# Will this change to a Trainium2 kernel pass its check?

The kernel runs 3 model parts in a row (bertl, mixerl, mpt1b) on the 8 cores of one Trainium2 chip. It is written with Tile and Bass and kept as a source tree under src/, which a build step joins into one file. The check builds it, runs it in the instruction-level simulator with the race detector on, and compares the outputs with a reference. The source before the change passes.

## The change

~~~diff
--- a/src/bertl/plan.py
+++ b/src/bertl/plan.py
@@ -10,7 +10,7 @@
     "wd": (59392, (128, 4, 1024), BF, 0, 4),
     "recvA": (86016, (128, 8, 96), BF, 0, 1),
     "recvB": (87552, (128, 8, 64), BF, 0, 1),
-    "y0B": (86016, (64, 1024), BF, 4, 4),
+    "y0B": (86016, (64, 1024), BF, 4, 5),
     "allxA0": (88576, (128, 8, 8, 48), BF, 0, 2),
     "allxA1": (94720, (128, 8, 8, 48), BF, 0, 2),
     "allxB": (100864, (128, 8, 8, 64), BF, 1, 3),
--- a/src/common/exchange.py
+++ b/src/common/exchange.py
@@ -10,13 +10,13 @@
     def __exit__(self, *exc):
         assert exc[0] or self.n == len(self.cc.sems), (self.name, self.n)
         return self.guard.__exit__(*exc)
-    def _send(self, out, in_, **word):
+    def _send(self, out, in_, hold, **word):
         sem = self.cc.sems[self.n]
         self.n += 1
         inc = self.cc.remote_dma_broadcast_einops(out, in_, remote_sem=sem, **word)
-        self.cc.wait_inc(sem, inc, acquire=[out])
-    def scatter(self, out, in_, pattern, **sizes):
-        self._send(out, in_, rearrange=pattern, sizes=sizes or None)
-    def gather(self, out, in_, pattern, **sizes):
-        self._send(out, in_, repeat=pattern, sizes=sizes or None)
+        self.cc.wait_inc(sem, inc, acquire=[out], block_collective=hold)
+    def scatter(self, out, in_, pattern, hold=False, **sizes):
+        self._send(out, in_, hold, rearrange=pattern, sizes=sizes or None)
+    def gather(self, out, in_, pattern, hold=False, **sizes):
+        self._send(out, in_, hold, repeat=pattern, sizes=sizes or None)
 
--- a/src/schedule.py
+++ b/src/schedule.py
@@ -63,28 +63,31 @@
         rows.out_proj(k, "B")
         rows.flip(k, "A")
         for c in range(2):
-            link.gather(a[f"allxA{c}"][:], a["x1TA"][:, c], "R p k t -> S p R k t")
+            link.gather(a[f"allxA{c}"][:], a["x1TA"][:, c], "R p k t -> S p R k t", hold=c == 0)
 def second_link(k):
     a = k.a
     with Link(k, "tokens", 9, [a["allxB"][:], *(a[f"rp{j}"][:] for j in range(6)), a["ht"][:], a["ot"][:]]) as link:
         rows.first_norm(k, "B")
         for m in range(4):
             up(k, "wu", "allxA0", "hidA0", m, "bertl")
+            if m == 2:
+                k.stream.use(stream.HEAD)
+                k.stream.gate()
+                mpt1b_loads.up(k)
         rows.flip(k, "B")
         link.gather(a["allxB"][:], a["x1TB"][:], "R p k t -> S p R k t")
         consts.columns(k, "vecs1", "cols1", 5)
         rows.keep(k, "A")
-        k.stream.gate()
-        mpt1b_loads.up(k)
         for j in range(3):
             mlp.down(k, a["wd"], a["hidA0"], j, a[f"part{j}"])
             send_part(k, link, f"rp{j}", f"part{j}")
         for m in range(4):
             up(k, "wu", "allxA1", "hidA1", m, "bertl")
-        rows.add_up(k, "A", [0, 1, 2], residual=True)
         for j in range(3, 6):
             mlp.down(k, a["wd"], a["hidA1"], j - 3, a[f"part{j}"])
             send_part(k, link, f"rp{j}", f"part{j}")
+            if j == 4:
+                rows.add_up(k, "A", [0, 1, 2], residual=True)
         rows.keep(k, "B")
         up(k, "wu", "allxB", "hidB", 0, "bertl")
         rows.add_up(k, "A", [3, 4])
@@ -105,10 +108,10 @@
 def third_link(k):
     a = k.a
     outs = [a[n][:] for n in ("alln0", "alln1", *(f"mrp{j}" for j in range(6)), *(f"rp{j}" for j in range(6, 10)))]
-    with Link(k, "channels", 14, [*outs, k.every[0][0:768, :], k.every[0][768:1280, :]]) as link:
+    with Link(k, "channels", 13, [*outs, k.every[0][0:768, :]]) as link:
         channels.flip(k)
         for c in range(2):
-            link.gather(a[f"alln{c}"][:], a["n1T"][:, c], "R p k t -> S p R k t")
+            link.gather(a[f"alln{c}"][:], a["n1T"][:, c], "R p k t -> S p R k t", hold=True)
         channels.keep(k)
         mlp.down(k, a["wd"], a["hidB"], 3, a["part9"])
         for j in range(6, 10):
@@ -117,32 +120,32 @@
         for c in range(2):
             for m in range(4):
                 up(k, "cwu", f"alln{c}", f"mhid{c}", m, "mixerl")
-            if c == 0:
-                k.stream.gate()
-                mpt1b_loads.down(k)
-                copy_out(k, 0, range(6))
+                if (c, m) == (0, 3):
+                    k.stream.gate()
+                    mpt1b_loads.down(k)
             for j in range(3 * c, 3 * c + 3):
                 mlp.down(k, a["cwd"], a[f"mhid{c}"], j % 3, a[f"mpart{j}"])
                 send_part(k, link, f"mrp{j}", f"mpart{j}")
                 if j == 0:
                     rows.add_up(k, "B", [6, 7, 8, 9])
                     rows.second_norm(k, "B")
-                    rows_out(k, link, 0, 6, 10, a["y0B"][:])
-                if j == 3:
-                    copy_out(k, 0, range(6, 10))
         channels.finish(k, 0)
         mpt1b_rows.norm(k)
 def fourth_link(k):
     a = k.a
-    every = [k.every[1][:, :], *(p[:, :] for p in k.pieces)]
-    with Link(k, "mpt", 18, [a[n][:] for n in ("palln", *(f"prp{i}" for i in range(8)))] + every) as link:
+    every = [k.every[0][768:1280, :], k.every[1][:, :], *(p[:, :] for p in k.pieces)]
+    with Link(k, "mpt", 19, [a[n][:] for n in ("palln", *(f"prp{i}" for i in range(8)))] + every) as link:
         mpt1b_rows.flip(k)
-        link.gather(a["palln"][:], a["pnT"][:], "R p k t -> S p R k t")
+        link.gather(a["palln"][:], a["pnT"][:], "R p k t -> S p R k t", hold=True)
         channels.finish(k, 1)
+        rows_out(k, link, 0, 6, 10, a["y0B"][:])
         rows_out(k, link, 1, 0, 6, a["y1"][:])
         for m in range(8):
             mlp.up(k, a[f"pwu{m // 4}"], a["phT"], a["phid"], m, None, 0, wm=m % 4, feed=None if m else mpt1b_rows.gains)
-        copy_out(k, 1, range(6))
+            if m == 1:
+                k.stream.gate()
+                copy_out(k, 0, range(10))
+                copy_out(k, 1, range(6))
         for i, (g, n) in enumerate(PIECES):
             mlp.down(k, a[f"pwd{n}"], a["phid"], g, a[f"ppart{i}"])
             link.scatter(a[f"prp{i}"][:], a[f"ppart{i}"][:], "R (S x) n -> S (R x) n", S=8)
~~~

## Review

The diff moves k.stream.gate() and the mpt1b_loads calls inside src/schedule.py, changes two Link counts and stretches y0B to phase 5. Which order of links, loads and gates does src/schedule.py set around those hunks before the change?

~~~text
$ cat -n src/schedule.py | sed -n '1,80p'
1	from src.bertl import rows
2	from src.bertl.attention import attention
3	from src.bertl import config as bertl
4	from src.bertl import loads as bertl_loads
5	from src.bertl import plan as bertl_plan
6	from src.common import consts, mlp, plan, stream
7	from src.common.arena import Arena, plan_of
8	from src.common.ctx import BF, Ctx
9	from src.common.exchange import Link
10	from src.common.section import Sems
11	from src.common.warm import warm
12	from src.mixerl import channels, tokens
13	from src.mixerl import config as mixerl
14	from src.mixerl import loads as mixerl_loads
15	from src.mixerl import plan as mixerl_plan
16	from src.mpt1b import loads as mpt1b_loads
17	from src.mpt1b import plan as mpt1b_plan
18	from src.mpt1b import rows as mpt1b_rows
19	from src.mpt1b.config import LAG, PIECES
20	def run(tc, ins, outs):
21	    k = Ctx(tc, ins, outs)
22	    k.a = Arena(tc.nc, plan_of([plan.PLAN, bertl_plan.PLAN, mixerl_plan.PLAN, mpt1b_plan.PLAN]))
23	    k.sems, k.stream = Sems(tc), stream.Stream(k)
24	    k.every = [tc.nc.dram_tensor(f"every{i}", list(o.shape), BF) for i, o in enumerate(outs[:2])]
25	    k.pieces = [tc.nc.dram_tensor(f"piece{i}", [128, 512], BF) for i in range(len(PIECES))]
26	    with tc.manual_schedule():
27	        tc.nc.scalar.preload_act_table_set("natural_log_exp_and_others")
28	        bertl_loads.head(k)
29	        consts.matrices(k)
30	        warm(k, 12, 3)
31	        k.pid = tc.nc.sync.partition_id()
32	        bertl_loads.own_rows(k)
33	        k.stream.use(stream.BODY)
34	        bertl_loads.rest(k)
35	        bertl_loads.vectors(k, "vecs1", mixerl.VECS)
36	        mixerl_loads.weights(k)
37	        first_link(k)
38	        second_link(k)
39	        third_link(k)
40	        fourth_link(k)
41	def up(k, w, x, hid, m, layer):
42	    cols, col = ("cols0", bertl.COL["b_up"]) if layer == "bertl" else ("cols1", mixerl.COL["b_c0up"])
43	    mlp.up(k, k.a[w], k.a[x], k.a[hid], m, k.a[cols], col)
44	def send_part(k, link, dst, src):
45	    link.scatter(k.a[dst][:], k.a[src][:], "R (S q) n -> S (R q) n", S=8)
46	def rows_out(k, link, i, first, last, src):
47	    dst = k.every[i][128 * first : 128 * last, :].rearrange("(j r q) c -> j r q c", r=8, q=16)
48	    link.gather(dst, src, "R (j q) c -> S j R q c", q=16)
49	def copy_out(k, i, tiles):
50	    for j in tiles:
51	        k.nc.sync.dma_start(out=k.outs[i][128 * j : 128 * j + 128, :], in_=k.every[i][128 * j : 128 * j + 128, :])
52	def first_link(k):
53	    a = k.a
54	    with Link(k, "attention", 4, [a[n][:] for n in ("recvA", "recvB", "allxA0", "allxA1")]) as link:
55	        rows.residual(k)
56	        rows.biases(k)
57	        attention(k)
58	        link.scatter(a["recvA"][:], a["mixA"][:], "R p S t -> S p R t")
59	        k.nc.scalar.preload_act_table_set("gelu_apprx_tanh_and_others")
60	        link.scatter(a["recvB"][:], a["mixB"][:], "R p S t -> S p R t")
61	        rows.out_proj(k, "A")
62	        rows.first_norm(k, "A")
63	        rows.out_proj(k, "B")
64	        rows.flip(k, "A")
65	        for c in range(2):
66	            link.gather(a[f"allxA{c}"][:], a["x1TA"][:, c], "R p k t -> S p R k t")
67	def second_link(k):
68	    a = k.a
69	    with Link(k, "tokens", 9, [a["allxB"][:], *(a[f"rp{j}"][:] for j in range(6)), a["ht"][:], a["ot"][:]]) as link:
70	        rows.first_norm(k, "B")
71	        for m in range(4):
72	            up(k, "wu", "allxA0", "hidA0", m, "bertl")
73	        rows.flip(k, "B")
74	        link.gather(a["allxB"][:], a["x1TB"][:], "R p k t -> S p R k t")
75	        consts.columns(k, "vecs1", "cols1", 5)
76	        rows.keep(k, "A")
77	        k.stream.gate()
78	        mpt1b_loads.up(k)
79	        for j in range(3):
80	            mlp.down(k, a["wd"], a["hidA0"], j, a[f"part{j}"])
~~~

Lines 33-40 put the stream on BODY and run four links; lines 77-78 gate and call mpt1b_loads.up after the allxB gather. From the same hunks of src/schedule.py: what is the old order in the second half, and which writes to y0B and every[0] sit in which link?

~~~text
$ cat -n src/schedule.py | sed -n '80,159p'
80	            mlp.down(k, a["wd"], a["hidA0"], j, a[f"part{j}"])
81	            send_part(k, link, f"rp{j}", f"part{j}")
82	        for m in range(4):
83	            up(k, "wu", "allxA1", "hidA1", m, "bertl")
84	        rows.add_up(k, "A", [0, 1, 2], residual=True)
85	        for j in range(3, 6):
86	            mlp.down(k, a["wd"], a["hidA1"], j - 3, a[f"part{j}"])
87	            send_part(k, link, f"rp{j}", f"part{j}")
88	        rows.keep(k, "B")
89	        up(k, "wu", "allxB", "hidB", 0, "bertl")
90	        rows.add_up(k, "A", [3, 4])
91	        up(k, "wu", "allxB", "hidB", 1, "bertl")
92	        rows.add_up(k, "A", [5])
93	        rows.second_norm(k, "A")
94	        tokens.norm(k)
95	        link.scatter(a["ht"][:], a["h"][:], "R (j q) (S c) -> S (R q) j c", S=8, q=16)
96	        for m in range(2, 4):
97	            up(k, "wu", "allxB", "hidB", m, "bertl")
98	        for j in (6, 7):
99	            mlp.down(k, a["wd"], a["hidB"], j - 6, a[f"part{j}"])
100	        tokens.up(k)
101	        tokens.down(k)
102	        link.scatter(a["ot"][:], a["o2"][:], "R (S q) j c -> S (j q) (R c)", S=8, q=16)
103	        mlp.down(k, a["wd"], a["hidB"], 2, a["part8"])
104	        channels.norm(k)
105	def third_link(k):
106	    a = k.a
107	    outs = [a[n][:] for n in ("alln0", "alln1", *(f"mrp{j}" for j in range(6)), *(f"rp{j}" for j in range(6, 10)))]
108	    with Link(k, "channels", 14, [*outs, k.every[0][0:768, :], k.every[0][768:1280, :]]) as link:
109	        channels.flip(k)
110	        for c in range(2):
111	            link.gather(a[f"alln{c}"][:], a["n1T"][:, c], "R p k t -> S p R k t")
112	        channels.keep(k)
113	        mlp.down(k, a["wd"], a["hidB"], 3, a["part9"])
114	        for j in range(6, 10):
115	            send_part(k, link, f"rp{j}", f"part{j}")
116	        rows_out(k, link, 0, 0, 6, a["y0A"][:])
117	        for c in range(2):
118	            for m in range(4):
119	                up(k, "cwu", f"alln{c}", f"mhid{c}", m, "mixerl")
120	            if c == 0:
121	                k.stream.gate()
122	                mpt1b_loads.down(k)
123	                copy_out(k, 0, range(6))
124	            for j in range(3 * c, 3 * c + 3):
125	                mlp.down(k, a["cwd"], a[f"mhid{c}"], j % 3, a[f"mpart{j}"])
126	                send_part(k, link, f"mrp{j}", f"mpart{j}")
127	                if j == 0:
128	                    rows.add_up(k, "B", [6, 7, 8, 9])
129	                    rows.second_norm(k, "B")
130	                    rows_out(k, link, 0, 6, 10, a["y0B"][:])
131	                if j == 3:
132	                    copy_out(k, 0, range(6, 10))
133	        channels.finish(k, 0)
134	        mpt1b_rows.norm(k)
135	def fourth_link(k):
136	    a = k.a
137	    every = [k.every[1][:, :], *(p[:, :] for p in k.pieces)]
138	    with Link(k, "mpt", 18, [a[n][:] for n in ("palln", *(f"prp{i}" for i in range(8)))] + every) as link:
139	        mpt1b_rows.flip(k)
140	        link.gather(a["palln"][:], a["pnT"][:], "R p k t -> S p R k t")
141	        channels.finish(k, 1)
142	        rows_out(k, link, 1, 0, 6, a["y1"][:])
143	        for m in range(8):
144	            mlp.up(k, a[f"pwu{m // 4}"], a["phT"], a["phid"], m, None, 0, wm=m % 4, feed=None if m else mpt1b_rows.gains)
145	        copy_out(k, 1, range(6))
146	        for i, (g, n) in enumerate(PIECES):
147	            mlp.down(k, a[f"pwd{n}"], a["phid"], g, a[f"ppart{i}"])
148	            link.scatter(a[f"prp{i}"][:], a[f"ppart{i}"][:], "R (S x) n -> S (R x) n", S=8)
149	            if i >= LAG:
150	                finish_piece(k, link, i - LAG)
151	        for i in range(len(PIECES) - LAG, len(PIECES)):
152	            finish_piece(k, link, i)
153	def finish_piece(k, link, i):
154	    g, n = PIECES[i]
155	    mpt1b_rows.finish(k, i)
156	    link.gather(k.pieces[i][:, :].rearrange("(j r q) c -> j r q c", r=8, q=8), k.a[f"y2_{i}"][:], "R (j q) c -> S j R q c", q=8)
157	    k.nc.sync.dma_start(out=k.outs[2][128 * g : 128 * g + 128, 512 * n : 512 * n + 512], in_=k.pieces[i][:, :])
~~~

The diff calls k.stream.use(stream.HEAD) and k.stream.gate(), and line 6 of src/schedule.py imports stream from src.common. In src/common/stream.py, what do HEAD, BODY, use and gate do, and on which semaphores or engines?

~~~text
$ cat -n src/common/stream.py | sed -n '1,60p'
1	HEAD, BODY = 12, 4
2	class Stream:
3	    def __init__(self, k):
4	        self.k, self.n, self.ring = k, 0, None
5	        self.rings = {n: [k.tc.alloc_semaphore(f"load{n}_{i}") for i in range(n)] for n in (HEAD, BODY)}
6	        self.turns = {HEAD: 0, BODY: 0}
7	        self.gate_sem, self.gates = k.tc.alloc_semaphore("gate"), 0
8	        self.use(HEAD)
9	    def use(self, ring):
10	        self.ring = ring
11	    def gate(self):
12	        k = self.k
13	        with k.tc.tile_critical(name="gate", done={}):
14	            k.nc.tensor.nop().then_inc(self.gate_sem, 1)
15	            self.gates += 1
16	            k.nc.sync.wait_ge(self.gate_sem, self.gates)
17	    def load(self, tensor, parts, queue=None):
18	        k, ring = self.k, self.rings[self.ring]
19	        sem = ring[self.turns[self.ring] % len(ring)]
20	        self.turns[self.ring] += 1
21	        self.n += 1
22	        with k.tc.tile_critical(name=f"load{self.n}", done={(sem, 16 * len(parts)): [tensor[:]]}):
23	            for out, src in parts:
24	                (queue or k.nc.sync).dma_start(out=out, in_=src).then_inc(sem, 16)
25	    def weight(self, tensor, src, c0=0):
26	        k, ring = self.k, self.rings[self.ring]
27	        kt, m = tensor.shape[1], tensor.shape[2]
28	        rows = src[:, c0 : c0 + m].rearrange("(k p) m -> p k m", p=128)
29	        step, at, counts = max(1, 1024 // m), self.turns[self.ring], [0] * len(ring)
30	        self.n += 1
31	        done = {}
32	        with k.tc.tile_critical(name=f"load{self.n}", done=done):
33	            for n, i in enumerate(range(0, kt, step)):
34	                r = (at + n) % len(ring)
35	                if counts[r]:
36	                    k.nc.sync.wait_ge(ring[r], counts[r])
37	                k.nc.sync.dma_start(out=tensor[:, i : i + step, :], in_=rows[:, i : i + step, :]).then_inc(ring[r], 16)
38	                counts[r] += 16
39	            done.update({(ring[r], c): [tensor[:]] for r, c in enumerate(counts) if c})
40	        self.turns[self.ring] = at + n + 1
41	    def row(self, tensor, src):
42	        self.load(tensor, [(tensor[:], src[:].unsqueeze(0).broadcast_to(list(tensor.shape)))])
~~~

stream.py lines 1-16 and 25-40: two rings (12 and 4 semaphores), weight waits on ring counts inside one critical; gate makes sync wait for a tensor nop. The diff's y0B, pwu and palln need places: which offset, shape and phases does each plan line in src/ give?

~~~text
$ grep -rnE '^    "?\w+"?.*\([0-9]+, \([0-9]+, ?[0-9]' src
src/mpt1b/plan.py:3:    "palln": (127488, (128, 8, 8, 32), BF, 4, 5),
src/mpt1b/plan.py:4:    "phT": (88576, (128, 16, 256), BF, 5, 5),
src/mpt1b/plan.py:5:    "phid": (96768, (128, 8, 2, 128), BF, 5, 5),
src/mpt1b/plan.py:6:    "pn": (117248, (96, 1024), BF, 5, 5),
src/mpt1b/plan.py:7:    "pnT": (119296, (128, 8, 32), BF, 5, 5),
src/bertl/plan.py:3:    "part": (4384, (128, 10, 2, 2), F32, 0, 1),
src/bertl/plan.py:4:    "bv": (4544, (128, 128), BF, 0, 0),
src/bertl/plan.py:5:    "wo": (34816, (128, 8, 1024), BF, 0, 1),
src/bertl/plan.py:6:    "hi": (34816, (96, 1024), BF, 2, 3),
src/bertl/plan.py:7:    "lo": (36864, (96, 1024), BF, 2, 3),
src/bertl/plan.py:8:    "hidB": (38912, (128, 4, 4, 128), BF, 3, 4),
src/bertl/plan.py:9:    "wu": (51200, (128, 8, 512), BF, 0, 3),
src/bertl/plan.py:10:    "wd": (59392, (128, 4, 1024), BF, 0, 4),
src/bertl/plan.py:11:    "recvA": (86016, (128, 8, 96), BF, 0, 1),
src/bertl/plan.py:12:    "recvB": (87552, (128, 8, 64), BF, 0, 1),
src/bertl/plan.py:13:    "y0B": (86016, (64, 1024), BF, 4, 4),
src/bertl/plan.py:14:    "allxA0": (88576, (128, 8, 8, 48), BF, 0, 2),
src/bertl/plan.py:15:    "allxA1": (94720, (128, 8, 8, 48), BF, 0, 2),
src/bertl/plan.py:16:    "allxB": (100864, (128, 8, 8, 64), BF, 1, 3),
src/bertl/plan.py:17:    "xT0": (129536, (128, 8, 640), BF, 0, 0),
src/bertl/plan.py:18:    "xT1": (139776, (128, 8, 640), BF, 0, 0),
src/bertl/plan.py:19:    "s": (133632, (128, 1024), F32, 1, 2),
src/bertl/plan.py:20:    "t": (137728, (128, 1024), F32, 1, 4),
src/bertl/plan.py:21:    "s2": (141824, (128, 1024), F32, 1, 4),
src/bertl/plan.py:22:    "x1TA": (145920, (128, 2, 8, 48), BF, 1, 1),
src/bertl/plan.py:23:    "t2": (145920, (128, 1024), F32, 2, 4),
src/bertl/plan.py:24:    "wq": (150016, (128, 8, 128), BF, 0, 0),
src/bertl/plan.py:25:    "wk": (152064, (128, 8, 128), BF, 0, 0),
src/bertl/plan.py:26:    "wv": (154112, (128, 8, 128), BF, 0, 0),
src/bertl/plan.py:27:    "q0": (156160, (128, 1280), BF, 0, 1),
src/bertl/plan.py:28:    "q1": (158720, (128, 1280), BF, 0, 1),
src/bertl/plan.py:29:    "k0": (161280, (128, 1280), BF, 0, 1),
src/bertl/plan.py:30:    "k1": (163840, (128, 1280), BF, 0, 1),
src/bertl/plan.py:31:    "v": (168960, (128, 10, 256), BF, 0, 1),
src/bertl/plan.py:32:    "nm": (174080, (128, 10, 128), BF, 0, 1),
src/bertl/plan.py:33:    "mixA": (176640, (128, 8, 96), BF, 0, 1),
src/bertl/plan.py:34:    "mixB": (178176, (128, 8, 64), BF, 0, 1),
src/bertl/plan.py:35:    "xbA": (183808, (96, 1024), F32, 0, 1),
src/bertl/plan.py:36:    "xbB": (187904, (64, 1024), F32, 0, 1),
src/bertl/plan.py:37:    "xoA": (192000, (96, 1024), BF, 0, 0),
(77 lines in all)
~~~

Lines 77-78 and 121-122 of src/schedule.py, which the diff moves, gate the sync engine and then call mpt1b_loads.up and mpt1b_loads.down, imported from src.mpt1b. Which tensors do these load, and through weight or load?

~~~text
$ cat -n src/mpt1b/loads.py | sed -n '1,30p'
1	def down(k):
2	    for i in range(4):
3	        k.stream.weight(k.a[f"pwd{i}"], k.ins["mpt1b_w_down"], 512 * i)
4	def up(k):
5	    for i in range(2):
6	        k.stream.weight(k.a[f"pwu{i}"], k.ins["mpt1b_w_up"], 512 * i)
~~~

mpt1b/loads.py lines 1-6: six stream.weight loads, pwd0-3 and pwu0-1. The plan list was cut at 40 of 77 lines, with y0B at 86016. Which plan entries, pwu and pwd among them, lie in later phases, 3 to 5, and do any begin inside y0B's 86016-88064?

~~~text
$ grep -rnE '(pw[ud]|ppart|prp|y2_|y0A|y1|alln|mhid|mrp|mpart|cw|"h"|"ht"|"o2"|"ot"|hid|rp\{|part\{|: \((8[0-9]{4})|PLAN|n1T|x1TB).*(\(|=)' src/mpt1b/plan.py
2:PLAN = {
3:    "palln": (127488, (128, 8, 8, 32), BF, 4, 5),
4:    "phT": (88576, (128, 16, 256), BF, 5, 5),
5:    "phid": (96768, (128, 8, 2, 128), BF, 5, 5),
10:    PLAN[f"pwd{_i}"] = (34816 + 8192 * _i, (128, 8, 512), BF, 5, 5)
12:    PLAN[f"pwu{_i}"] = (150016 + 16384 * _i, (128, 16, 512), BF, 2, 5)
14:    PLAN[f"prp{_i}"] = (100864 + 1024 * _i, (128, 512), BF, 5, 5)
15:    PLAN[f"ppart{_i}"] = (109056 + 1024 * _i, (128, 512), BF, 5, 5)
16:    PLAN[f"y2_{_i}"] = (67584 + 1024 * _i, (16, 512), BF, 5, 5)
~~~

From mixerl_plan.PLAN, which line 22 of src/schedule.py passes to plan_of: which tiles does src/mixerl place, at which offsets and in which phases, and does one lie over y0B's bytes 86016 to 88064 (1024 columns of 2 bytes) in phase 5?

~~~text
$ grep -rnE '\(.*, [0-9], [0-9]\)|PLAN' src/mixerl/plan.py
2:PLAN = {
3:    "wtu": (6144, (128, 6, 512), BF, 0, 4),
4:    "wtd": (12288, (128, 4, 768), BF, 0, 4),
5:    "cwu": (18432, (128, 8, 512), BF, 0, 4),
6:    "cwd": (26624, (128, 4, 1024), BF, 0, 4),
7:    "r_gt": (79872, (96, 1024), BF, 0, 4),
8:    "r_bt": (81920, (96, 1024), BF, 0, 4),
9:    "r_bcd": (83968, (96, 1024), BF, 0, 4),
10:    "ht": (4544, (128, 6, 128), BF, 1, 3),
11:    "ot": (194048, (96, 1024), BF, 1, 3),
12:    "x1m": (183808, (96, 1024), F32, 3, 4),
13:    "h": (187904, (96, 1024), BF, 3, 3),
14:    "h1": (189952, (128, 4, 128), BF, 3, 3),
15:    "o2": (190976, (128, 6, 128), BF, 3, 3),
16:    "n1": (196096, (96, 1024), BF, 3, 4),
17:    "n1T": (203264, (128, 2, 8, 48), BF, 3, 4),
18:    "alln0": (88576, (128, 8, 8, 48), BF, 3, 4),
19:    "alln1": (94720, (128, 8, 8, 48), BF, 3, 4),
20:    "mhid0": (109056, (128, 4, 3, 128), BF, 4, 4),
21:    "mhid1": (112128, (128, 4, 3, 128), BF, 4, 4),
22:    "y1": (204800, (96, 1024), BF, 4, 5),
25:    PLAN[f"mpart{_j}"] = (115200 + 2048 * _j, (128, 1024), BF, 4, 4)
26:    PLAN[f"mrp{_j}"] = (_at, (128, 1024), BF, 3, 4)
~~~

The diff passes block_collective=hold to wait_inc in src/common/exchange.py, while Link takes a count of semaphores (9, 14 and 18 before the change). In lib/concourse, where is block_collective defined and what does it affect?

~~~text
$ grep -rnE block_collective lib/concourse
(library or docs, not printed)
~~~

mixerl holds phase-5 y1 at 204800 alone in those lines; mpt1b puts pwu0 at 150016 with phases 2-5 and pwd0 at 34816; block_collective sits in lib/concourse/tile.py lines 607-806 and open_sends.py 656. Which other tiles of src/ live in phase 5, and which with phases past 0 sit at 150016-189999?

~~~text
$ grep -rnE '[0-9], 5\)|x1TB|xoB|PLAN\[|_at|\(1[5-8][0-9]{4}, .*([1-5], [0-5]|0, [2-5])\)|\((8[2-9][0-9]{3}|20[0-9]{4}),' src
src/mpt1b/plan.py:3:    "palln": (127488, (128, 8, 8, 32), BF, 4, 5),
src/mpt1b/plan.py:4:    "phT": (88576, (128, 16, 256), BF, 5, 5),
src/mpt1b/plan.py:5:    "phid": (96768, (128, 8, 2, 128), BF, 5, 5),
src/mpt1b/plan.py:6:    "pn": (117248, (96, 1024), BF, 5, 5),
src/mpt1b/plan.py:7:    "pnT": (119296, (128, 8, 32), BF, 5, 5),
src/mpt1b/plan.py:10:    PLAN[f"pwd{_i}"] = (34816 + 8192 * _i, (128, 8, 512), BF, 5, 5)
src/mpt1b/plan.py:12:    PLAN[f"pwu{_i}"] = (150016 + 16384 * _i, (128, 16, 512), BF, 2, 5)
src/mpt1b/plan.py:14:    PLAN[f"prp{_i}"] = (100864 + 1024 * _i, (128, 512), BF, 5, 5)
src/mpt1b/plan.py:15:    PLAN[f"ppart{_i}"] = (109056 + 1024 * _i, (128, 512), BF, 5, 5)
src/mpt1b/plan.py:16:    PLAN[f"y2_{_i}"] = (67584 + 1024 * _i, (16, 512), BF, 5, 5)
src/bertl/inproj.py:37:            if n in (2, 5):
src/bertl/rows.py:13:        s.ends(m, a["xbA"], a["xbB"], a["xoA"], a["xoB"], a["r_bo"])
src/bertl/plan.py:11:    "recvA": (86016, (128, 8, 96), BF, 0, 1),
src/bertl/plan.py:12:    "recvB": (87552, (128, 8, 64), BF, 0, 1),
src/bertl/plan.py:13:    "y0B": (86016, (64, 1024), BF, 4, 4),
src/bertl/plan.py:14:    "allxA0": (88576, (128, 8, 8, 48), BF, 0, 2),
src/bertl/plan.py:38:    "xoB": (194048, (64, 1024), BF, 0, 0),
src/bertl/plan.py:42:    "x1TB": (202240, (128, 8, 64), BF, 2, 2),
src/bertl/plan.py:43:    "hidA0": (203264, (128, 4, 3, 128), BF, 2, 2),
src/bertl/plan.py:44:    "hidA1": (206336, (128, 4, 3, 128), BF, 2, 2),
src/bertl/plan.py:45:    "y0A": (209408, (96, 1024), BF, 2, 4),
src/bertl/plan.py:48:    PLAN["r_" + _n] = (67584 + 2048 * _i, (96, 1024), BF, 0, 4 if _n in ("gm", "bm") else 2)
src/bertl/plan.py:50:    PLAN[f"p{_i}"] = (109056 + 2048 * _i, (128, 2, 512), BF, 1, 1)
src/bertl/plan.py:51:PLAN["ls"] = (117248, (128, 512), F32, 1, 1)
src/bertl/plan.py:52:PLAN["rec"] = (119296, (128, 512), F32, 1, 1)
src/bertl/plan.py:54:    PLAN[f"x{_j}"] = (109056 + 2048 * _j, (128, 1024), BF, 0, 0)
src/bertl/plan.py:56:    PLAN[f"part{_j}"] = (109056 + 2048 * _j, (128, 1024), BF, 2, 3)
src/bertl/plan.py:57:    PLAN[f"rp{_j}"] = (121344 + 2048 * _j, (128, 1024), BF, 1, 3)
src/bertl/plan.py:59:    PLAN[f"part{6 + _j}"] = (43008 + 2048 * _j, (128, 1024), BF, 3, 4)
src/bertl/plan.py:60:    PLAN[f"rp{6 + _j}"] = (100864 + 2048 * _j, (128, 1024), BF, 4, 4)
src/bertl/loads.py:13:        if j in (3, 4, 5):
src/schedule.py:74:        link.gather(a["allxB"][:], a["x1TB"][:], "R p k t -> S p R k t")
src/common/arena.py:34:            self.placed[name] = self.nc.alloc_sbuf_tensor_at(name, list(shape), dt, offset=BASE + off)
src/common/plan.py:3:    "ident": (0, (128, 128), BF, 0, 5),
src/common/plan.py:4:    "ones": (256, (128, 128), BF, 0, 5),
src/common/plan.py:5:    "selA": (1024, (128, 6, 96), BF, 0, 5),
src/common/plan.py:6:    "selB": (2176, (128, 4, 64), BF, 0, 5),
src/common/plan.py:7:    "s16": (2688, (128, 16), BF, 0, 5),
src/common/plan.py:11:    "cols1": (3424, (128, 46), F32, 0, 5),
src/common/plan.py:14:    PLAN[f"ln{_i}"] = (3616 + 96 * _i, (128, 24), F32, 0, 5)
(50 lines in all)
~~~

Link in the diff uses self.guard and self.cc.sems, and line 23 of src/schedule.py builds Sems, line 22 Arena. In src/common, how many semaphores can a link have (a 19th is now asked for), and how does the arena treat overlapping tiles?

~~~text
$ grep -rnE 'class |[Ss]ems|phase|overlap|assert|guard|alloc|collective|alias|Sems|lo, |plan_of|place' src/common
src/common/section.py:1:class Line:
src/common/section.py:15:class Sems:
src/common/section.py:18:        self.sets = [{n: tc.alloc_semaphore(f"{n}_{i}") for n in names} for i in range(3)]
src/common/section.py:23:class Section:
src/common/section.py:27:        nc, sems = self.k.nc, self.k.sems.take()
src/common/section.py:28:        self.pe = Line(self, nc.tensor, sems["pe"])
src/common/section.py:29:        self.act = Line(self, nc.scalar, sems["act"])
src/common/section.py:30:        self.dve = Line(self, nc.vector, sems["dve"])
src/common/section.py:31:        self.pool = Line(self, nc.gpsimd, sems["pool"])
src/common/section.py:34:        self.guard = self.k.tc.tile_critical(name=self.name, done=self.done)
src/common/section.py:35:        self.guard.__enter__()
src/common/section.py:45:        return self.guard.__exit__(*exc)
src/common/ctx.py:8:class Ctx:
src/common/ctx.py:11:        self.a = self.sems = self.stream = self.pid = self.s = None
src/common/arena.py:5:def plan_of(layers):
src/common/arena.py:9:            assert name not in plan, name
src/common/arena.py:18:        assert off % 32 == 0 and off + size <= SIZE, (name, off, size)
src/common/arena.py:21:    for i, (lo, hi, first, last, name) in enumerate(spans):
src/common/arena.py:25:            assert last < first2 or last2 < first, f"{name} [{lo}, {hi}) and {name2} [{lo2}, {hi2}) share bytes in one phase"
src/common/arena.py:26:class Arena:
src/common/arena.py:29:        self.nc, self.plan, self.placed = nc, plan, {}
src/common/arena.py:30:        self.pairs = [nc.alloc_psum_tensor(f"pair{i}", [128, 2, 512], F32) for i in range(4)]
src/common/arena.py:32:        if name not in self.placed:
src/common/arena.py:34:            self.placed[name] = self.nc.alloc_sbuf_tensor_at(name, list(shape), dt, offset=BASE + off)
src/common/arena.py:35:        return self.placed[name]
src/common/stream.py:2:class Stream:
src/common/stream.py:5:        self.rings = {n: [k.tc.alloc_semaphore(f"load{n}_{i}") for i in range(n)] for n in (HEAD, BODY)}
src/common/stream.py:7:        self.gate_sem, self.gates = k.tc.alloc_semaphore("gate"), 0
src/common/exchange.py:2:class Link:
src/common/exchange.py:5:        self.guard = k.tc.collective(replica_groups=layout.GROUPS, shared_outs=outs, sems=sends)
src/common/exchange.py:7:        self.cc = self.guard.__enter__()
src/common/exchange.py:11:        assert exc[0] or self.n == len(self.cc.sems), (self.name, self.n)
src/common/exchange.py:12:        return self.guard.__exit__(*exc)
src/common/exchange.py:14:        sem = self.cc.sems[self.n]
~~~

The earlier grep for block_collective pointed to lib/concourse/tile.py lines 734-806, the signature, docstring and body of wait_inc, which the diff's hold reaches. What does a held wait execute, on which engine, and what does it block?

~~~text
$ cat -n lib/concourse/tile.py | sed -n '728,807p'
(library or docs, not printed)
~~~

The wait_inc docstring says a held wait executes on Pool and blocks later sends of that collective. src/common/arena.py line 25 asserts disjoint phases; the section grep set no bound on Link slots. Two questions stay open: what does Tile do when a later tile_critical reuses a semaphore in done, and is 19 slots too many for one collective?

~~~text
$ grep -rnE 'at most|[Tt]oo many|MAX_[A-Z]*(SEM|SLOT)|reus(e|es|ed|ing)\b.*sem|(rebase|clear|zero)[a-z]* .*(critical|done)|``done|len\(sems\) *[<>]|same semaphore' lib/concourse/tile.py
(library or docs, not printed)
~~~

The search answered neither question: it pointed to tile.py lines 500, 1494, 1496, 2037 and 2360, which give no rule for a reused done semaphore and no exact bound for 19 slots. Slot counts per link agree: 14 becomes 13 and 18 becomes 19, since one rows_out moves. What does the check on the changed kernel return?

## Verdict

1. The change lengthens y0B, moves its gather to fourth_link, holds Pool after four gathers, loads mpt1b weights on HEAD and moves gates and an add_up.
2. Bytes: y0B ends at 86016+1024*2=88064; r_bcd ends at 83968+1024*2=86016; phT begins at 88576. arena.py line 25 asserts that no shared bytes meet in one phase. The printed phase-5 list shows nothing else in that range, though its last 10 of 50 lines were cut.
3. pwu: its plan phases already begin at 2. The new gate still follows up for m=0..2 on allxA0 in PE program order, and x1TB lies at 202240. That Tile orders the DMA behind the sends of mixA and mixB is likely, not read.
4. Counts: third_link sends 2+4+6+1=13, fourth_link 1+1+1+8+8=19, as exchange.py line 11 asserts. An exact bound for 19 slots was not found; open.
5. HEAD: pwu0 and pwu1 issue 8+8=16 DMAs on 12 semaphores, so some are reused across criticals. BODY with 4 was reused the same way; open, weighed as unlikely to fail.
6. Deadlock weighs most: a held wait_inc executes on Pool and holds the link's later sends. Each held set was sent by the core before its wait, and schedule.py lines 64-66, 109-111 and 139-140 put the flips before it. No later send of the link is needed for those arrivals, so it likely passes.

Forecast: passes.

## The check

~~~text
tile_stack_bertl_mixerl_mpt1b.py: 32 modules, 1170 lines
Relative error of output 0 in the simulator: 3.112e-03
Relative error of output 1 in the simulator: 4.528e-03
Relative error of output 2 in the simulator: 5.285e-03
1 passed
~~~

## What the pass rests on

The changed kernel passed with three relative errors below 6e-03. wait_inc's docstring says an executed wait need not name a buffer, while acquire is what readers wait on. Does tile.py state a check on a shared_outs buffer whose arrival no acquire names, once the wait is held?

~~~text
$ grep -rnE 'shared_outs|acquire=' lib/concourse/tile.py
(library or docs, not printed)
~~~

The earlier look in src/common/exchange.py through grep showed fragments at lines 2-14; the diff changes _send there. How do the lines of the changed file that carry the acquire argument read exactly?

~~~text
$ cat -n src/common/exchange.py | sed -n '1,22p'
1	from src.common import layout
2	class Link:
3	    def __init__(self, k, name, sends, outs):
4	        self.k, self.name, self.n = k, name, 0
5	        self.guard = k.tc.collective(replica_groups=layout.GROUPS, shared_outs=outs, sems=sends)
6	    def __enter__(self):
7	        self.cc = self.guard.__enter__()
8	        self.k.link = self
9	        return self
10	    def __exit__(self, *exc):
11	        assert exc[0] or self.n == len(self.cc.sems), (self.name, self.n)
12	        return self.guard.__exit__(*exc)
13	    def _send(self, out, in_, hold, **word):
14	        sem = self.cc.sems[self.n]
15	        self.n += 1
16	        inc = self.cc.remote_dma_broadcast_einops(out, in_, remote_sem=sem, **word)
17	        self.cc.wait_inc(sem, inc, acquire=[out], block_collective=hold)
18	    def scatter(self, out, in_, pattern, hold=False, **sizes):
19	        self._send(out, in_, hold, rearrange=pattern, sizes=sizes or None)
20	    def gather(self, out, in_, pattern, hold=False, **sizes):
21	        self._send(out, in_, hold, repeat=pattern, sizes=sizes or None)
~~~

open_sends.py line 656 mentioned wait_inc with block_collective in a message. Which messages around it does the file raise, and do any concern an arrival that no later access waits for?

~~~text
$ grep -rnE 'raise |acquire|always_assert|nobody|never waited' lib/concourse/open_sends.py
(library or docs, not printed)
~~~

The search in tile.py pointed to line 629, on acquire, acquire_for_writing and what the token does not imply, and exchange.py line 17 carries both the acquire and the hold; open_sends.py raises at line 200 alone. What does the collective's docstring around 629 say orders a reader against an arrival?

~~~text
$ cat -n lib/concourse/tile.py | sed -n '604,664p'
(library or docs, not printed)
~~~

The docstring answered it: wait_inc declares data readiness through acquire and acquire_for_writing, and the collective's order token on the Pool queue does not imply it. Does the kernel fail if held waits keep the hold and lose acquire?

Line 17 of src/common/exchange.py gives each arrival wait acquire=[out], which makes later readers of allxA0, alln0, alln1 and palln wait for the peers' rows. The change adds a Pool wait to those four gathers, and that wait holds back the link's later sends. With the acquire taken from the held waits, the matmuls of up on allxA0 keep no wait on the peers' arrivals. The first read of allxA0 should then happen before all eight cores' rows have landed.

~~~diff
--- a/src/common/exchange.py
+++ b/src/common/exchange.py
@@ -14,7 +14,7 @@
         sem = self.cc.sems[self.n]
         self.n += 1
         inc = self.cc.remote_dma_broadcast_einops(out, in_, remote_sem=sem, **word)
-        self.cc.wait_inc(sem, inc, acquire=[out], block_collective=hold)
+        self.cc.wait_inc(sem, inc, acquire=[] if hold else [out], block_collective=hold)
     def scatter(self, out, in_, pattern, hold=False, **sizes):
         self._send(out, in_, hold, rearrange=pattern, sizes=sizes or None)
     def gather(self, out, in_, pattern, hold=False, **sizes):
~~~

The build should pass and the run should fail on the first read of allxA0 in up of second_link, likely reported as an uninitialized read; a RaceCondition naming allxA0 is the second likely form.

~~~text
tile_stack_bertl_mixerl_mpt1b.py: 32 modules, 1170 lines
E   concourse.bass_interp.WorkerRaceCondition: Worker process crashed during simulation: 1 (exit code 1), 2 (exit code 1), 3 (exit code 1), 4 (exit code 1), 5 (exit code 1), 6 (exit code 1), 7 (exit code 1), 8 (exit code 1)
E   Worker 1 raised bass_rust.RaceCondition: Multi-core race on timed_kernel/allxA0_404: prior op issued by core 0, current op issued by core 0 (detected on core 0)
E   READ(timed_kernel/allxA0_404) without proper synchronization with prior op WRITE(timed_kernel/allxA0_404) that updates collective_2_88 to 2, but this READ only waited on collective_2_88 >= 0.
E   Prior Instruction I-1225 :  PL RemoteDMABroadcastHostgenTriggerAnt wait:S[DMAHOSTGEN1_88]>=16 out=[dt.bfloat16@timed_kernel/allxA0_404_set:[[3072, 128], [1, 3072]]] in=[dt.bfloat16@timed_kernel/x1TA_1201_set:[[768, 128], [1, 384]]] contiguous_bytes=768 remote_sem=132 remote_sem_name=collective_2_88 local_sem_update=SyncUpdate(sync_type='semaphore', id=152, ant_name='DMAHOSTGEN3_88', update_mode='sem-add-imm', update_value=16, update_reg=None) src_stride_d=0 src_stride_i=262144 src_stride_j=0 dst_stride_s=768 dst_stride_i=262144 dst_stride_j=0 dim_i=128 dim_j=1 dst_shared=False cce=0 cce_dtype=0 replica_group_size=8 port_peer_only=False  layer=timed_kernel
E   Current Instruction I-1278 :  PE Matmult wait:S[DMAHOSTGEN3_88]>=16 out=[dt.float32@pair1_set:[[1024, 128], [1, 384]]] in=[dt.bfloat16@timed_kernel/allxA0_404_set:[[3072, 128], [384, 8], [1, 48]], dt.bfloat16@timed_kernel/wu_303_set:[[4096, 128], [1, 128]]] start_tensor_calc=True stop_tensor_calc=False tile_size=(128, 128) tile_position=(0, 0)  layer=timed_kernel
E   Prior WRITE AP: PhysicalAccessPattern(ap=[[3072, 128], [1, 384]], offset=0, dtype=dt.bfloat16, dynamic_ap_info=None, memref='timed_kernel/allxA0_404', memsetref='timed_kernel/allxA0_404_set', shape_register=None, bass_ap=None)
E   Current READ AP: PhysicalAccessPattern(ap=[[3072, 128], [384, 8], [1, 48]], offset=0, dtype=dt.bfloat16, dynamic_ap_info=None, memref='timed_kernel/allxA0_404', memsetref='timed_kernel/allxA0_404_set', shape_register=None, bass_ap=None)
E   Shadow view of prior WRITE:771
E   Shadow view of current READ:772
E   Prior Instruction Traceback:
E     File "test_sim_stack_bertl_mixerl_mpt1b.py", line 1161, in test_tile_stack_bertl_mixerl_mpt1b
E       _rtest()
E     File "test_sim_stack_bertl_mixerl_mpt1b.py", line 867, in test_tile_stack_bertl_mixerl_mpt1b
E       _ret = tile_stack_bertl_mixerl_mpt1b_kernel(tc, ins, outs)
E     File "src/main.py:6, in tile_stack_bertl_mixerl_mpt1b_kernel
E       schedule__run(tc, ins, outs)
E     File "src/schedule.py:37, in schedule__run
E       schedule__first_link(k)
E     File "src/schedule.py:66, in schedule__first_link
E       link.gather(a[f"allxA{c}"][:], a["x1TA"][:, c], "R p k t -> S p R k t", hold=c == 0)
E     File "src/common/exchange.py:21, in gather
E       self._send(out, in_, hold, repeat=pattern, sizes=sizes or None)
E     File "src/common/exchange.py:16, in _send
E       inc = self.cc.remote_dma_broadcast_einops(out, in_, remote_sem=sem, **word)
E     File "concourse/tile.py", line 989, in remote_dma_broadcast_einops
E     File "concourse/bass.py", line 830, in remote_dma_broadcast_einops
E   Current Instruction Traceback:
E     File "test_sim_stack_bertl_mixerl_mpt1b.py", line 1161, in test_tile_stack_bertl_mixerl_mpt1b
E       _rtest()
E     File "test_sim_stack_bertl_mixerl_mpt1b.py", line 867, in test_tile_stack_bertl_mixerl_mpt1b
E       _ret = tile_stack_bertl_mixerl_mpt1b_kernel(tc, ins, outs)
E     File "src/main.py:6, in tile_stack_bertl_mixerl_mpt1b_kernel
E       schedule__run(tc, ins, outs)
E     File "src/schedule.py:38, in schedule__run
E       schedule__second_link(k)
E     File "src/schedule.py:72, in schedule__second_link
E       schedule__up(k, "wu", "allxA0", "hidA0", m, "bertl")
E     File "src/schedule.py:43, in schedule__up
...
E     File "src/common/mlp.py:16, in common_mlp__up
E       mm = nc.tensor.matmul(bank, lhsT=w[:, f, wm * 128 : (wm + 1) * 128], rhs=x[:, :, f, :] if len(x.shape) == 4 else x[:, f, :], start=f == 0, stop=f == kt - 1)
E   caused by RuntimeError: in instruction I-1278: OpDebugInfo(OpDebugInfoData { op_name: None, tensorizer_id: None, filename: Some("tile_stack_bertl_mixerl_mpt1b.py"), lineno: Some(711), bass_funcname: Some("common_mlp__up"), kernel_name: Some("test_tile_stack_bertl_mixerl_mpt1b:timed_kernel"), 
E   (The other workers' errors are in this exception's `raised`, and on stderr.)
1 failed
~~~

## Why

In `src/common/exchange.py`, line 17 of the changed file adds `block_collective=hold` and still passes `acquire=[out]`, so the matmuls of `up` on `allxA0` keep their wait for the arrivals; this version passed. With `acquire` emptied for held waits and the hold kept, the run failed: worker 1 raised a RaceCondition between the broadcast into `allxA0`, issued by core 0 and updating `collective_2_88` to 2, and a PE Matmult on core 0 that had waited on `collective_2_88` only for >= 0. The runs do not isolate the other held tiles, the hold itself, the changed gates, the HEAD ring, the longer phase of `y0B` or the counts 13 and 19.

In these runs the reads of `allxA0` held where its arrival wait named it in `acquire`, and raced where the hold stayed without `acquire`.

Read before the verdict: src/schedule.py:1-80, src/schedule.py:80-159, src/common/stream.py:1-60, src/mpt1b/loads.py:1-30, lib/concourse/tile.py:728-807.
